# Will this change to a Trainium2 kernel pass its check?

The kernel runs 3 model parts in a row (qformer, siglip, santa) on the 8 cores of one Trainium2 chip. It is written with Tile and Bass and kept as a source tree under src/, which a build step joins into one file. The check builds it, runs it in the instruction-level simulator with the race detector on, and compares the outputs with a reference. The source before the change passes.

## The change

~~~diff
--- a/src/common/exchange.py
+++ b/src/common/exchange.py
@@ -5,36 +5,26 @@
 POOL, SP = mybir.EngineType.Pool, mybir.EngineType.SP
 class Exchanges:
     def __init__(self, k, names, shared, gated, put):
-        self.k = k
-        self.manager = k.tc.collective(replica_groups=ALL, shared_outs=[t[:] for t in shared], sems=len(names) + 1)
+        self.k, self.pauses = k, gated
+        self.manager = k.tc.collective(replica_groups=ALL, shared_outs=[t[:] for t in shared], sems=len(names))
         self.c = self.manager.__enter__()
-        *sems, self.local = self.c.sems
-        self.sem = dict(zip(names, sems))
+        self.sem = dict(zip(names, self.c.sems))
         self.gates = {n: put(f"gate_{n}", [1, 2], F32) for n in gated}
-    def _local(self, name):
-        return self.local if name in self.gates else None
-    def _sent(self, inc, sources):
-        self.c.wait_inc(self.local, inc, acquire_for_writing=sources, block_collective=True)
     def _open(self, name):
-        self.k.nc.gpsimd.memset(self.gates[name][:], 0.0)
+        for _ in range(self.pauses.get(name, -1) + 1):
+            self.k.nc.gpsimd.memset(self.gates[name][:], 0.0)
     def _send(self, name, got, given, between=None, **pattern):
-        inc = self.c.remote_dma_broadcast_einops(got, given, remote_sem=self.sem[name], local_sem=self._local(name), **pattern)
+        inc = self.c.remote_dma_broadcast_einops(got, given, remote_sem=self.sem[name], **pattern)
         self.c.wait_inc(self.sem[name], inc, acquire=[got])
         if between:
             between()
-        if name in self.gates:
-            self._sent(self.k.nc.gpsimd.remote_dma_broadcast_local_sem_inc, [given])
-            self._open(name)
+        self._open(name)
     def scatter_columns(self, name, got, given, more):
         inc = self.c.remote_dma_broadcast_einops(got, given, remote_sem=self.sem[name], rearrange="R p S f -> S p R f")
-        for i, (to, given) in enumerate(more):
-            local = self._local(name) if i == len(more) - 1 else None
-            how = dict(remote_sem=self.sem[name], local_sem=local, rearrange="R p S f -> S (R p) f")
-            inc += self.c.remote_dma_broadcast_einops(to, given, **how)
+        for to, given in more:
+            inc += self.c.remote_dma_broadcast_einops(to, given, remote_sem=self.sem[name], rearrange="R p S f -> S (R p) f")
         self.c.wait_inc(self.sem[name], inc, acquire=[got, *[to for to, _ in more]])
-        if name in self.gates:
-            self._sent(self.k.nc.gpsimd.remote_dma_broadcast_local_sem_inc, [given])
-            self._open(name)
+        self._open(name)
     def gather(self, name, got, given, between=None):
         self._send(name, got, given, between, repeat="R p f -> S p R f")
     def _to(self, arm, rank):
@@ -51,14 +41,10 @@
         for arm in self.k.tc.SwitchCoreId([POOL], n=128):
             rank = arm.logical % 8
             e = rank % 2
-            how = dict(remote_sem=self.sem[name], local_sem=self._local(name))
             for h in (1 - e, e):
-                self.c.remote_dma(got[:, e, :], given[h][:], **how, **self._to(arm, rank - e + h))
-            if name in self.gates:
-                self._sent(2 * 16, [g[:] for g in given])
+                self.c.remote_dma(got[:, e, :], given[h][:], remote_sem=self.sem[name], **self._to(arm, rank - e + h))
         self.c.wait_inc(self.sem[name], 2 * 16, acquire=[got[:]])
-        if name in self.gates:
-            self._open(name)
+        self._open(name)
     def on_first(self, engine):
         for arm in self.k.tc.SwitchCoreId([engine], n=128):
             if not arm.logical % 8:
--- a/src/schedule.py
+++ b/src/schedule.py
@@ -22,7 +22,7 @@
 from src.siglip.config import EARLY, LATE
 from src.siglip.pack import gains, pack
 from src.siglip.plan import Plan as SiglipPlan
-GATED = ("o_0", "v", "mix1", "x1_0", "y_1", "s_x0_0", "s_x1e_0", "s_ye_0", "t_q")
+GATED = dict(o_0=8, v=0, mix1=0, x1_0=8, y_1=12, s_x0_0=8, s_mix=0, s_x1l_0=8, s_ye_0=5, t_h_0=5, t_q=0)
 class Memory:
     def __init__(self, a):
         self.kept = a.region("kept", 25 * 1024)
@@ -77,7 +77,6 @@
         qformer.first_out(k, p)
         qformer.cross_queries(k, p)
         st.after("v")
-        siglip_load.loads(k, s, st)
         qformer_load.late(k, p, st)
         qformer_load.up_weights(k, p, st)
         qformer.cross_half(k, p)
@@ -85,39 +84,42 @@
         qformer_load.down_weights(k, p, st)
         qformer.second_out(k, p)
         st.after("x1_0")
-        siglip_load.out_weights(k, s, st, slice(0, 4))
+        siglip_load.loads(k, s, st)
         santa_load.half(k, st, "w_q", t.w_q, 0)
         qformer.ffn(k, p)
         pack(k, s)
         st.after("y_1")
-        siglip_load.down_weights(k, s, st)
-        siglip_load.out_rest(k, s, st)
+        siglip_load.out_weights(k, s, st, slice(0, 4))
+        santa_load.half(k, st, "w_q", t.w_q, 1)
         between(k, p, s)
         st.after("s_x0_0")
         siglip_load.out_weights(k, s, st, slice(4, 8))
-        santa_load.half(k, st, "w_q", t.w_q, 1)
         siglip_load.up_weights(k, s, st)
-        santa_load.new_weights(k, t, st)
+        siglip_load.out_rest(k, s, st)
         gains(k, s)
         siglip.attention(k, s)
         natural(k, "y0_rows", p.y0T, p.y0, 6, (6,))
         send(k, "y0", k.y0_all, p.y0)
         santa.query_weights(k, t)
+        st.after("s_mix")
+        siglip_load.down_weights(k, s, st)
         siglip.out(k, s)
-        santa.new_weights(k, t)
-        st.after("s_x1e_0")
+        siglip.late_send(k, s)
+        st.after("s_x1l_0")
         santa_load.cache(k, "k_past", t.k_nat, st)
-        santa_load.cache(k, "v_past", t.v_nat, st)
-        siglip.late_send(k, s)
+        santa_load.new_weights(k, t, st)
         siglip.early_ffn(k, s)
         st.after("s_ye_0")
-        for i in range(2):
-            santa_load.half(k, st, "w_o", t.w_o, i)
+        santa_load.cache(k, "v_past", t.v_nat, st)
         siglip.late_up(k, s)
         last(k, s, t)
+        st.after("t_h_0")
+        santa_load.half(k, st, "w_o", t.w_o, 0)
+        santa.new_weights(k, t)
         siglip.late_down(k, s, "s_down_l", (0, 1))
         santa.queries_half(k, t)
         st.after("t_q")
+        santa_load.half(k, st, "w_o", t.w_o, 1)
         for _ in k.x.on_first(SP):
             store(k, k.outs[0], k.y0_all)
         santa.turn_keys(k, t)
--- a/src/siglip/load.py
+++ b/src/siglip/load.py
@@ -5,8 +5,9 @@
 def loads(k, p, st):
     gate = st.gate
     for t, name in zip(p.w_raw, ("w_q", "w_v", "w_k")):
-        st.load(t, (t[:], blocks(k, name)), queue=k.nc.scalar)
-    st.gate = gate
+        queue = k.nc.scalar if name == "w_v" else None
+        st.gate = gate if queue else st.gate
+        st.load(t, (t[:], blocks(k, name)), queue=queue)
 def up_weights(k, p, st):
     w = blocks(k, "w_up")
     st.load(p.w_up, (p.w_up[:, :, 0:FF], w[:, :, bass.ds(k.pid * FF, FF)]), (p.w_up[:, :, FF:], w[:, :, bass.ds(k.pid * REST + 8 * FF, REST)]))
--- a/src/siglip/residual.py
+++ b/src/siglip/residual.py
@@ -25,5 +25,5 @@
     s.dve.did(nc.vector.tensor_tensor(p.xb[:], p.r[:], wide("s_b_down", 32), ALU.add))
     w = lambda j, m: p.w_up[:, j, 128 * m : min(128 * m + 128, FF + REST)]
     p.b_up.make(k, s, w, 9, "s_b_m", [(0, 4, 128, "s_b_up", 0), (4, 1, REST, "s_b_up_rest", 0)], 4)
-    warm(k, 8)
+    warm(k, 10)
 
~~~

## Review

The diff rewrites the load order in src/schedule.py and turns GATED from a tuple into a dict of pauses. This read is to find out how Memory places the regions and what st is.

~~~text
$ cat -n src/schedule.py | sed -n '1,80p'
1	from src.common.arena import BF, Arena
2	from src.common.attend import Scratch
3	from src.common.consts import Consts
4	from src.common.exchange import SP, Exchanges
5	from src.common.lines import Section
6	from src.common.norm import Norm
7	from src.common.rows_out import natural, send, store
8	from src.common.setup import more_vectors, setup
9	from src.common.stream import Stream
10	from src.common.warm import Warm
11	from src.common.vectors import Columns, Stack
12	from src.qformer import layer as qformer
13	from src.qformer import load as qformer_load
14	from src.qformer.plan import Plan as QformerPlan
15	from src.santa import layer as santa
16	from src.santa import load as santa_load
17	from src.santa import residual as santa_residual
18	from src.santa.plan import Plan as SantaPlan
19	from src.siglip import layer as siglip
20	from src.siglip import load as siglip_load
21	from src.siglip import residual as siglip_residual
22	from src.siglip.config import EARLY, LATE
23	from src.siglip.pack import gains, pack
24	from src.siglip.plan import Plan as SiglipPlan
25	GATED = ("o_0", "v", "mix1", "x1_0", "y_1", "s_x0_0", "s_x1e_0", "s_ye_0", "t_q")
26	class Memory:
27	    def __init__(self, a):
28	        self.kept = a.region("kept", 25 * 1024)
29	        self.early = a.region("early", 44544)
30	        self.outs = a.region("outs", 24576)
31	        self.siglip = a.region("siglip", 29120)
32	        self.siglip_out = a.region("siglip_out", 20736)
33	        self.work = a.region("work", 62 * 1024)
34	        self.last = self.work.again(36 * 1024)
35	class State:
36	    def __init__(self, tc, ins, outs):
37	        self.tc, self.nc, self.ins, self.outs = tc, tc.nc, ins, outs
38	        self.arena = Arena(self.nc)
39	        self.memory = m = Memory(self.arena)
40	        put = m.kept.put
41	        self.sems = {n: tc.alloc_semaphore("line_" + n) for n in ("pe", "act", "dve", "pool")}
42	        self.consts, self.norm, self.attn = Consts(self, put), Norm(put), Scratch(put)
43	        self.stack, self.stack2, self.stack3, self.stack4 = (Stack(put, f"stack{i}", n) for i, n in enumerate((3, 20, 48, 100)))
44	        columns = Columns(self.stack, self.stack2, self.stack3, self.stack4)
45	        self.col, self.wide, self.cols, self.col16 = columns.col, columns.wide, columns.cols, columns.col16
46	        self.stream, self.warm = Stream(self), Warm(put, BF)
47	        self.y0_all = self.nc.dram_tensor("y0_all", [256, 768], BF)
48	        self.y1_all = self.nc.dram_tensor("y1_all", [256, 1152], BF)
49	def between(k, p, s):
50	    with Section(k, "q_end") as sec:
51	        a = qformer.close(k, sec, p)
52	        siglip_residual.enter(k, sec, s, p.y0T, a)
53	    s.x0.send(k)
54	def last(k, s, t):
55	    with Section(k, "s_end") as sec:
56	        sec.dve.touch(s.y1T[:, :, 0:12])
57	        santa_residual.enter(k, sec, t, s.y1T, siglip.close(k, sec, s, EARLY, 0))
58	    t.h.send(k)
59	def run(tc, ins, outs):
60	    k = State(tc, ins, outs)
61	    m, st = k.memory, k.stream
62	    p, s, t = QformerPlan(m), SiglipPlan(m), SantaPlan(m)
63	    with tc.manual_schedule():
64	        halves = [*p.x, p.o, p.y, *s.halves(), t.h]
65	        names = ["k", "v", "mix1", "y0", "s_mix", "y1", "t_res", "t_q", "t_mix", "t_y", *[n for h in halves for n in h.names()]]
66	        shared = [*p.shared(), *s.shared(), *t.shared(), k.y0_all, k.y1_all]
67	        k.x = Exchanges(k, names, shared, GATED, m.kept.put)
68	        setup(k, p, lambda k, s: santa.tables(k, s, t))
69	        qformer_load.first(k, p, st)
70	        qformer_load.later_vectors(k, k.stack3)
71	        more_vectors(k, "vectors3", k.nc.sync, k.stack3)
72	        qformer.self_half(k, p)
73	        st.after("o_0")
74	        qformer_load.cross(k, p, st)
75	        extra = [*siglip_load.vectors(k, k.stack4), *santa_load.vectors(k, t, k.stack4)]
76	        more_vectors(k, "vectors4", k.nc.sync, k.stack4, extra)
77	        qformer.first_out(k, p)
78	        qformer.cross_queries(k, p)
79	        st.after("v")
80	        siglip_load.loads(k, s, st)
~~~

Lines 26-34 place the regions kept, early, outs, siglip, siglip_out and work, with last reusing work from 36 KiB on likely; lines 46 and 61 make st a Stream. This read of src/common/stream.py, imported at line 9, is to find what after and load do with gates and queues.

~~~text
$ cat -n src/common/stream.py | sed -n '1,60p'
1	SLOTS = 12
2	RUN = 768
3	def chunks(n, run=RUN):
4	    parts = -(-n // run)
5	    cuts = [n * i // parts for i in range(parts + 1)]
6	    return [slice(a, b) for a, b in zip(cuts, cuts[1:])]
7	class Stream:
8	    def __init__(self, k):
9	        self.k, self.turn, self.gate = k, 0, None
10	        self.ring = [k.tc.alloc_semaphore(f"ring{i}") for i in range(SLOTS)]
11	    def take(self):
12	        self.turn += 1
13	        return self.ring[(self.turn - 1) % SLOTS]
14	    def load(self, tensor, *parts, reads=(), run=RUN, queue=None):
15	        sem, queue = self.take(), queue or self.k.nc.sync
16	        gate, self.gate = self.gate, None
17	        tensors = [t[:] for t in (tensor, gate, *reads) if t is not None]
18	        pieces = [(v[..., c], x[..., c]) for v, x in parts for c in chunks(v.shape[-1], run)]
19	        with self.k.tc.tile_critical(name=f"load{self.turn}", done={(sem, 16 * len(pieces)): tensors}):
20	            if gate is not None:
21	                queue.keepalive_nop([queue.lower_ap(gate[:])])
22	            for view, source in pieces:
23	                queue.dma_start(out=view, in_=source).then_inc(sem, 16)
24	    def after(self, event):
25	        self.gate = self.k.x.gates[event] if isinstance(event, str) else event
~~~

Stream.load at lines 14-23 hands the gate tile and the target to tile_critical with one of 12 ring semaphores, and after at line 25 picks k.x.gates. This grep from m in line 62 is to find which regions of Memory the three plans put their tiles in.

~~~text
$ grep -rnE '\.put\(|put = |put, |\bput\b.*=|again\(|region\(|m\.(kept|early|outs|siglip|siglip_out|work|last)\b' src
src/schedule.py:28:        self.kept = a.region("kept", 25 * 1024)
src/schedule.py:29:        self.early = a.region("early", 44544)
src/schedule.py:30:        self.outs = a.region("outs", 24576)
src/schedule.py:31:        self.siglip = a.region("siglip", 29120)
src/schedule.py:32:        self.siglip_out = a.region("siglip_out", 20736)
src/schedule.py:33:        self.work = a.region("work", 62 * 1024)
src/schedule.py:34:        self.last = self.work.again(36 * 1024)
src/schedule.py:40:        put = m.kept.put
src/schedule.py:43:        self.stack, self.stack2, self.stack3, self.stack4 = (Stack(put, f"stack{i}", n) for i, n in enumerate((3, 20, 48, 100)))
src/schedule.py:46:        self.stream, self.warm = Stream(self), Warm(put, BF)
src/schedule.py:67:        k.x = Exchanges(k, names, shared, GATED, m.kept.put)
src/common/halves.py:5:    def __init__(self, put, name, cuts, width, give=None):
src/common/halves.py:23:    def __init__(self, put, name, cuts, width=32):
src/common/warm.py:3:    def __init__(self, put, dtype):
src/common/arena.py:23:    def region(self, name, size):
src/common/arena.py:38:    def again(self, offset=0):
src/common/vectors.py:3:    def __init__(self, put, name, rows, dtype=BF):
src/common/carry.py:6:    def __init__(self, put, name, n):
src/qformer/plan.py:12:        p = m.early.put
src/qformer/plan.py:19:        p = m.outs.put
src/qformer/plan.py:21:        p = m.kept.put
src/qformer/plan.py:24:        p = m.work.put
src/santa/plan.py:7:        p = m.early.again().put
src/santa/plan.py:11:        p = m.kept.put
src/santa/plan.py:14:        p = m.outs.again().put
src/santa/plan.py:16:        p = m.last.put
src/siglip/plan.py:10:        p = m.siglip.put
src/siglip/plan.py:14:        p = m.early.again(24576).put
src/siglip/plan.py:16:        p = m.siglip_out.put
src/siglip/plan.py:18:        p = m.kept.put
src/siglip/plan.py:21:        p = m.work.again().put
~~~

The grep shows that src/santa/plan.py lines 7 and 14 reuse early and outs from offset 0, line 16 uses last, and src/siglip/plan.py lines 14 and 21 reuse early from 24576 and work. This read is to find which Santa tiles, w_q, w_o, k_nat and v_nat among them, lie there and at what sizes.

~~~text
$ cat -n src/santa/plan.py | sed -n '1,50p'
1	from src.common.arena import BF, F32
2	from src.common.carry import Carried
3	from src.common.halves import Gathered
4	CUTS = (0, 9)
5	class Plan:
6	    def __init__(self, m):
7	        p = m.early.again().put
8	        self.kv_raw = p("t_kv_raw", [128, 16, 32], BF)
9	        self.kv_f32, self.w_kv = p("t_kv_f32", [128, 16, 32], F32), p("t_w_kv", [128, 9, 32], BF)
10	        self.w_q, self.w_o = ([p(f"t_{n}{i}", [128, 8, 256], BF) for i in range(2)] for n in ("w_q", "w_o"))
11	        p = m.kept.put
12	        self.row = p("t_row", [1, 256], BF)
13	        self.pick, self.mask = p("t_pick", [128, 12], BF), p("t_mask", [12, 192], BF)
14	        p = m.outs.again().put
15	        self.k_nat, self.v_nat = p("t_k_nat", [80, 12, 4, 128], BF), p("t_v_nat", [80, 12, 4, 128], BF)
16	        p = m.last.put
17	        self.kT = p("t_kT", [128, 12 * 321 + 48], BF)
18	        self.res_give, self.res_got = p("t_res_give", [128, 16 * 12], BF), p("t_res_got", [128, 8, 24], BF)
19	        self.h = Gathered(p, "t_h", CUTS, 12)
20	        self.b_q, self.b_kv = Carried(p, "c_t_q", 2), Carried(p, "c_t_kv", 1)
21	        self.q_give, self.q_got = p("t_q_give", [128, 8, 24], BF), p("t_q_got", [128, 24, 24], BF)
22	        self.kv_give, self.k_new, self.v_new = p("t_kv_give", [32, 8, 12], BF), p("t_k_new", [128, 12], BF), p("t_v_new", [128, 12], BF)
23	        self.v_rows, self.p_new = p("t_v_rows", [12, 128], BF), p("t_p_new", [12, 192], BF)
24	        self.pT = p("t_pT", [81, 4, 192], BF)
25	        self.rows = p("t_rows", [128, 2, 322], BF)
26	        self.mix_give, self.mix_all = p("t_mix_give", [128, 192], BF), p("t_mix_all", [128, 11, 192], BF)
27	        self.y, self.y_all = p("t_y", [96, 256], BF), p("t_y_all", [96, 8, 256], BF)
28	    def shared(self):
29	        return [self.res_got, *self.h.all, self.q_got, self.k_new, self.v_new, self.mix_all, self.y_all]
~~~

The grep over src put the Q-Former tiles of src/qformer/plan.py at lines 12, 19, 21 and 24 in early, outs, kept and work. This read is to find their sizes, so that the bytes that the Santa and SigLIP tiles take over can be worked out.

~~~text
$ cat -n src/qformer/plan.py | sed -n '1,60p'
1	from src.common.arena import BF, F32
2	from src.common.attend import Rings
3	from src.common.carry import Carried
4	from src.common.halves import Gathered, Scattered
5	SELF = Rings(rows=(0, 1), shifted=(2, 3), sums=(5,), outputs=(4,))
6	CROSS = Rings(rows=(0, 1), shifted=(2, 3), sums=(5,), outputs=(4, 6))
7	TURN = (7, 0, 1, 2)
8	KEYS, VALUES = (6, 5), (4, 1)
9	CUTS = (0, 6)
10	class Plan:
11	    def __init__(self, m):
12	        p = m.early.put
13	        self.w_q, self.w_k, self.w_v, self.w_cq = (p(n, [128, 6, 128], BF) for n in ("w_q", "w_k", "w_v", "w_cq"))
14	        self.x_nat = [p("x_nat0", [96, 768], BF), p("x_nat1", [80, 768], BF), p("x_nat2", [80, 768], BF)]
15	        self.x_own = p("x_own", [32, 768], BF)
16	        self.mem_nat = [p("mem_nat0", [128, 4, 768], BF), p("mem_nat1", [128, 4, 640], BF)]
17	        self.w_ck, self.w_cv = (p(n, [128, 11, 192], BF) for n in ("w_ck", "w_cv"))
18	        self.memT = p("memT", [128, 11, 512], BF)
19	        p = m.outs.put
20	        self.w_o, self.w_co = p("w_o", [128, 1, 768], BF), p("w_co", [128, 8, 768], BF)
21	        p = m.kept.put
22	        self.y0T = p("y0T", [128, 6, 32], BF)
23	        self.y0 = p("y0", [32, 768], BF)
24	        p = m.work.put
25	        self.w_up = p("w_up", [128, 6, 384], BF)
26	        self.w_down = p("w_down", [128, 3, 768], BF)
27	        self.xT = p("xT", [128, 6, 256], BF)
28	        self.row_v = p("q_row_v", [1, 128], BF)
29	        self.masked_bias = p("masked_bias", [128, 2], F32)
30	        self.b_cq, self.b_up, self.b_co = Carried(p, "c_b_cq", 1), Carried(p, "c_b_up", 3), Carried(p, "c_b_co", 6)
31	        self.qz = p("qz", [128, 3, 128], BF)
32	        self.kT = p("kT", [128, 2, 512], BF)
33	        self.v = p("v", [128, 2, 4 * 128], BF)
34	        self.kT_self = p("kT_self", [128, 256], BF)
35	        self.v_self = p("v_self", [128, 2, 128], BF)
36	        self.k_give, self.v_give = ([p(f"{n}_give{h}", [128, 512], BF) for h in range(2)] for n in "kv")
37	        self.mix_give = p("mix_give", [128, 8, 32], BF)
38	        self.mix_got = p("mix_got", [128, 8, 32], BF)
39	        self.o = Scattered(p, "o", CUTS)
40	        self.xb = p("xb", [128, 6, 32], F32)
41	        self.r = p("r", [128, 6, 32], F32)
42	        x0 = Gathered(p, "x0", CUTS, 32)
43	        self.x = [x0, Gathered(p, "x1", CUTS, 32, x0.give)]
44	        self.hid = p("hid", [128, 3, 256], BF)
45	        self.y = Scattered(p, "y", (0, 4, 6))
46	    def shared(self):
47	        return [self.kT, self.v, self.mix_got, *self.o.got, *self.x[0].all, *self.x[1].all, *self.y.got]
~~~

The grep over src put the SigLIP tiles of src/siglip/plan.py at lines 10, 14, 16, 18 and 21 in siglip, early from 24576, siglip_out, kept and work. This read is to find their sizes and the halves that s.halves() adds to the list in line 64 of src/schedule.py.

~~~text
$ cat -n src/siglip/plan.py | sed -n '1,60p'
1	from src.common.arena import BF, F32
2	from src.common.attend import Rings
3	from src.common.carry import Carried
4	from src.common.halves import Gathered, Scattered
5	from src.siglip.config import FF, REST, WIDTH
6	IN_CUTS = (0, 6)
7	ATTEND = Rings(rows=(0, 1, 7), shifted=(2, 3), sums=(5,), outputs=(6, 4))
8	class Plan:
9	    def __init__(self, m):
10	        p = m.siglip.put
11	        self.w_qkv = p("s_w_qkv", [128, 9, 4, 108], BF)
12	        self.w_up = p("s_w_up", [128, 9, FF + REST], BF)
13	        self.w_down = p("s_w_down", [128, 5, 1152], BF)
14	        p = m.early.again(24576).put
15	        self.w_raw = [p(f"s_raw_{n}", [128, 9, 144], BF) for n in ("q", "v", "k")]
16	        p = m.siglip_out.put
17	        self.w_o = [p("s_w_o0", [128, 4, 1152], BF), p("s_w_o1", [128, 5, 1152], BF)]
18	        p = m.kept.put
19	        self.y1T = p("s_y1T", [128, 9, 32], BF)
20	        self.y1 = p("s_y1", [32, 1152], BF)
21	        p = m.work.again().put
22	        self.x0 = Gathered(p, "s_x0", IN_CUTS, 32)
23	        self.x1 = [Gathered(p, f"s_x1{g}", (0, 9), w) for g, w in zip("el", WIDTH)]
24	        self.mix_got = p("s_mix_got", [128, 9, 32], BF)
25	        self.b_pack, self.b_up = Carried(p, "c_s_pack", 4), Carried(p, "c_s_up", 5)
26	        self.qk = p("s_qk", [108, 4, 256], BF)
27	        self.v = p("s_v", [128, 2, 144], BF)
28	        self.mix_give, self.ext_give = p("s_mix_give", [128, 8, 32], BF), p("s_ext_give", [16, 8, 32], BF)
29	        self.r = p("s_r", [128, 9, 32], F32)
30	        self.xb = p("s_xb", [128, 9, 32], F32)
31	        self.hid = [p(f"s_hid_{g}", [128, 5, 8 * w], BF) for g, w in zip("el", WIDTH)]
32	        self.y = [Scattered(p, f"s_y{g}", (0, 9), w) for g, w in zip("el", WIDTH)]
33	    def halves(self):
34	        return [self.x0, *self.x1, *self.y]
35	    def shared(self):
36	        return [*self.x0.all, *self.x1[0].all, *self.x1[1].all, self.mix_got, *self.y[0].got, *self.y[1].got]
~~~

The plans show overlaps, among them: 4096-byte Santa w_q and w_o halves over Q-Former w_v, w_cq, x_nat, x_own and mem_nat, s_raw over w_ck, w_cv and memT, k_nat and v_nat over w_o and w_co. Open hazards: overwritten tiles, sends without local semaphore, ring slots of 12, kept bytes, gate order. This grep asks how many ring turns each load function takes.

~~~text
$ grep -rnE 'st\.load\(|stream|\.take\(|st\.after\(|\.gates|^def .*\bst\b|for .* in .*:$.*load|\.gate\b' src
src/schedule.py:9:from src.common.stream import Stream
src/schedule.py:46:        self.stream, self.warm = Stream(self), Warm(put, BF)
src/schedule.py:61:    m, st = k.memory, k.stream
src/schedule.py:73:        st.after("o_0")
src/schedule.py:79:        st.after("v")
src/schedule.py:84:        st.after("mix1")
src/schedule.py:87:        st.after("x1_0")
src/schedule.py:92:        st.after("y_1")
src/schedule.py:96:        st.after("s_x0_0")
src/schedule.py:108:        st.after("s_x1e_0")
src/schedule.py:113:        st.after("s_ye_0")
src/schedule.py:120:        st.after("t_q")
src/common/rows_out.py:2:from src.common.stream import chunks
src/common/stream.py:9:        self.k, self.turn, self.gate = k, 0, None
src/common/stream.py:15:        sem, queue = self.take(), queue or self.k.nc.sync
src/common/stream.py:16:        gate, self.gate = self.gate, None
src/common/stream.py:25:        self.gate = self.k.x.gates[event] if isinstance(event, str) else event
src/common/setup.py:5:    nc, c, act, sp, take = k.nc, k.consts, k.nc.scalar, k.nc.sync, k.stream.take
src/common/setup.py:38:    parts, sem = [*stack.parts, *[x for _, *xs in extra for x in xs]], k.stream.take()
src/common/exchange.py:13:        self.gates = {n: put(f"gate_{n}", [1, 2], F32) for n in gated}
src/common/exchange.py:15:        return self.local if name in self.gates else None
src/common/exchange.py:19:        self.k.nc.gpsimd.memset(self.gates[name][:], 0.0)
src/common/exchange.py:25:        if name in self.gates:
src/common/exchange.py:35:        if name in self.gates:
src/common/exchange.py:57:            if name in self.gates:
src/common/exchange.py:60:        if name in self.gates:
src/qformer/load.py:32:def first(k, p, st):
src/qformer/load.py:34:    st.load(p.w_o, (p.w_o[:, 0, :], k.ins["qformer_w_o"][own_columns(k.pid), :]))
src/qformer/load.py:37:        st.load(t, (t[:], src[:, :, cols]))
src/qformer/load.py:38:    st.load(p.w_ck, (p.w_ck[:], blocks(k, "w_ck")))
src/qformer/load.py:39:    st.load(p.x_own, (p.x_own[0:12, :], x[bass.ds(k.pid * 12, 12), :]), (p.x_own[12:32, :], x[bass.ds(k.pid * 20 + 96, 20), :]))
src/qformer/load.py:40:def cross(k, p, st):
src/qformer/load.py:41:    st.load(p.w_cv, (p.w_cv[:], blocks(k, "w_cv")))
src/qformer/load.py:42:    st.load(p.w_cq, (p.w_cq[:], blocks(k, "w_cq")[:, :, own_columns(k.pid)]))
src/qformer/load.py:43:def out_weights(k, name, t, st):
src/qformer/load.py:45:    st.load(t, *[(t[:, e::2, :], src[64 * e : 64 * e + 128, :, :]) for e in range(2)])
src/qformer/load.py:46:def late(k, p, st):
src/qformer/load.py:48:def up_weights(k, p, st):
src/qformer/load.py:49:    st.load(p.w_up, (p.w_up[:], blocks(k, "w_up")))
src/qformer/load.py:50:def down_weights(k, p, st):
(59 lines in all)
~~~

The grep shows one ring turn per load in src/qformer/load.py, but cut the Santa and SigLIP rows, so those turns remain open. The weightier question comes from the deleted local_sem and acquire_for_writing in src/common/exchange.py: where in lib is it decided how a source sent without a local semaphore is treated?

~~~text
$ grep -rnE 'local_sem|acquire_for_writing' lib/concourse
(library or docs, not printed)
~~~

That grep pointed to lib/concourse/kernels/custom_comms/mesh.py line 100; the rule in full was not shown. santa.new_weights moves behind last() in src/schedule.py, while santa_residual.enter runs inside last(). Which lines write and read w_kv, kv_raw and b_kv?

~~~text
$ grep -rnE 'w_kv|kv_raw|kv_f32|b_kv|new_weights|kv_give|s_x1l|late_send|def cache|w_q\[|t_w_q|k_nat|v_nat' src
src/schedule.py:100:        santa_load.new_weights(k, t, st)
src/schedule.py:107:        santa.new_weights(k, t)
src/schedule.py:109:        santa_load.cache(k, "k_past", t.k_nat, st)
src/schedule.py:110:        santa_load.cache(k, "v_past", t.v_nat, st)
src/schedule.py:111:        siglip.late_send(k, s)
src/qformer/self_attention.py:15:    n = pe.did(chain(nc, qps, [(p.w_q[:, j, :], p.xT[:, j, :]) for j in range(6)]))
src/santa/layer.py:23:def new_weights(k, p):
src/santa/layer.py:24:    with Section(k, "t_new_weights") as s:
src/santa/layer.py:25:        projections.new_weights(k, s, p, 5)
src/santa/layer.py:31:        s.dve.touch(p.q_give[:, :, 0:12], p.kv_give)
src/santa/layer.py:34:    k.x.scatter_columns("t_q", p.q_got[:, 8:16, :], p.q_give[:], [(p.k_new[:], p.kv_give[0:16]), (p.v_new[:], p.kv_give[16:32])])
src/santa/projections.py:7:    return p.w_q[j // 8][:, j % 8, :]
src/santa/projections.py:12:def new_weights(k, s, p, bank):
src/santa/projections.py:14:    p.b_kv.make(k, s, lambda j, i: p.kv_raw[:, j, :], 16, "t_b_a", [(0, 1, 32, "t_b_kv", 0)], bank)
src/santa/projections.py:15:    s.dve.did(nc.vector.tensor_tensor(p.kv_f32[:], p.kv_raw[:], k.wide("t_g_a", 32), ALU.mult))
src/santa/projections.py:17:    s.dve.did(nc.vector.tensor_tensor(p.w_kv[:, 0:7, :], p.kv_f32[:, 0:7, :], p.kv_f32[:, 9:16, :], ALU.add))
src/santa/projections.py:18:    s.dve.did(nc.vector.tensor_copy(p.w_kv[:, 7:9, :], p.kv_f32[:, 7:9, :]))
src/santa/projections.py:24:    marks.append(s.pe.did(chain(nc, ps[2], [(p.w_kv[:, j, :], p.h.block(j)) for j in range(9)])))
src/santa/projections.py:30:    c = s.dve.did(nc.vector.tensor_scalar(p.kv_give[:], views[2], p.b_kv.col(0, 0, 32), None, ALU.add))
src/santa/projections.py:32:    s.hand(p.kv_give, c)
src/santa/plan.py:8:        self.kv_raw = p("t_kv_raw", [128, 16, 32], BF)
src/santa/plan.py:9:        self.kv_f32, self.w_kv = p("t_kv_f32", [128, 16, 32], F32), p("t_w_kv", [128, 9, 32], BF)
src/santa/plan.py:15:        self.k_nat, self.v_nat = p("t_k_nat", [80, 12, 4, 128], BF), p("t_v_nat", [80, 12, 4, 128], BF)
src/santa/plan.py:20:        self.b_q, self.b_kv = Carried(p, "c_t_q", 2), Carried(p, "c_t_kv", 1)
src/santa/plan.py:22:        self.kv_give, self.k_new, self.v_new = p("t_kv_give", [32, 8, 12], BF), p("t_k_new", [128, 12], BF), p("t_v_new", [128, 12], BF)
src/santa/attention.py:63:            chain(nc, o[:, here], [(p.v_nat[:, seq, i, :], p.pT[0:80, i, here]) for i in range(4)], start=seq == 0, stop=False)
src/santa/load.py:3:def cache(k, name, t, st):
src/santa/load.py:6:def new_weights(k, p, st):
src/santa/load.py:7:    st.load(p.kv_raw, *[(p.kv_raw[:, :, 16 * n : 16 * n + 16], blocks(k, name)) for n, name in enumerate(("w_k", "w_v"))])
src/santa/load.py:16:        stack.add("t_b_kv", i["santa_" + name][:], 1, 16, start=16 * n)
src/santa/keys.py:11:                ins = nc.tensor.transpose(ps[:, b, at : at + 80], p.k_nat[0:80, 3 * g + b, i, :], k.consts.ident[0:80, 0:80])
src/siglip/layer.py:30:def late_send(k, p):
~~~

src/santa/projections.py writes w_kv at lines 17-18 and reads it at line 24, and names b_kv at lines 14 and 30; kv_raw is loaded at src/santa/load.py line 7. GATED grows from nine to eleven gates in kept. Which sizes in src/common count toward the room for two more?

~~~text
$ grep -rnE 'put\(|def put|p\(f?"|put = |raise|assert|def __init__|align|size|self\.(at|end|used|next)|alloc' src/common
src/common/turn.py:4:    assert n * rows <= 1024
src/common/turn.py:11:    assert n <= 8
src/common/norm.py:7:    def __init__(self, put):
src/common/norm.py:8:        self.cen, self.out, self.sq = put("n_cen", [128, 288], F32), put("n_out", [128, 288], F32), put("n_sq", [128, 288], BF)
src/common/norm.py:9:        self.near, self.rstd = put("n_near", [128, 288], BF), put("n_rstd", [128, 32], F32)
src/common/halves.py:5:    def __init__(self, put, name, cuts, width, give=None):
src/common/halves.py:7:        self.give = give or [put(f"{name}_give{i}", [128, hi - lo, width], BF) for i, (lo, hi) in enumerate(spans(cuts))]
src/common/halves.py:8:        self.all = [put(f"{name}_all{i}", [128, 8, (hi - lo) * width], BF) for i, (lo, hi) in enumerate(spans(cuts))]
src/common/halves.py:23:    def __init__(self, put, name, cuts, width=32):
src/common/halves.py:25:        self.give, self.got = ([put(f"{name}_{n}{i}", [128, 8, width * (hi - lo)], BF) for i, (lo, hi) in enumerate(spans(cuts))] for n in ("give", "got"))
src/common/warm.py:3:    def __init__(self, put, dtype):
src/common/warm.py:4:        self.source = put("warm", [128, 512], dtype)
src/common/arena.py:7:    def __init__(self, nc):
src/common/arena.py:10:        self.slab = nc.alloc_sbuf_tensor("slab", [128, SLAB], mybir.dt.uint8)
src/common/arena.py:12:        self.psum = [nc.alloc_psum_tensor(f"bank{i}", [128, 512], F32) for i in range(8)]
src/common/arena.py:19:        assert end <= SLAB, f"{name} ends at {end}, past the slab"
src/common/arena.py:20:        t = self.nc.alloc_sbuf_tensor_at(name, list(shape), dtype, offset=self.base + offset)
src/common/arena.py:23:    def region(self, name, size):
src/common/arena.py:24:        r = Region(self, name, self.top, size)
src/common/arena.py:25:        self.top += size
src/common/arena.py:26:        assert self.top <= SLAB, f"{name} ends at {self.top}"
src/common/arena.py:32:    def __init__(self, arena, name, start, size):
src/common/arena.py:33:        self.arena, self.name, self.start, self.size, self.top = arena, name, start, size, start
src/common/arena.py:34:    def put(self, name, shape, dtype):
src/common/arena.py:36:        assert self.top <= self.start + self.size, f"{name} ends at {self.top - self.start} of {self.size} in {self.name}"
src/common/arena.py:39:        return Region(self.arena, self.name, self.start + offset, self.size - offset)
src/common/lines.py:3:    def __init__(self, engine, sem):
src/common/lines.py:21:    def __init__(self, k, name):
src/common/stream.py:8:    def __init__(self, k):
src/common/stream.py:10:        self.ring = [k.tc.alloc_semaphore(f"ring{i}") for i in range(SLOTS)]
src/common/consts.py:6:    def __init__(self, k, put):
src/common/consts.py:7:        self.ones, self.twos, self.ident = (put(n, [128, 128], BF) for n in ("ones", "twos", "ident"))
src/common/consts.py:8:        self.epses = put("epses", [128, 2], F32)
src/common/vectors.py:3:    def __init__(self, put, name, rows, dtype=BF):
src/common/vectors.py:4:        self.rows, self.used, self.at, self.parts = rows, 0, {}, []
src/common/vectors.py:5:        self.raw = put(name + "_raw", [rows, 128], dtype)
src/common/vectors.py:6:        self.cols, self.cols16 = put(name + "_cols", [128, rows], F32), put(name + "_cols16", [128, rows], BF)
src/common/vectors.py:8:        if name not in self.at:
src/common/vectors.py:10:            self.at[name] = (self.used, n)
src/common/vectors.py:11:            self.used += n
(55 lines in all)
~~~

The cut output gives most kept sizes but not Scratch, so kept room stays open; src/common/arena.py line 36 asserts the end of a region. w_kv and b_kv in src/santa/projections.py now lie closer to queries_half, which reads them. How does Section in src/common/lines.py order touch, hand and the other engines?

~~~text
$ cat -n src/common/lines.py | sed -n '1,60p'
1	import re
2	class Line:
3	    def __init__(self, engine, sem):
4	        self.engine, self.sem, self.n = engine, sem, 0
5	    def did(self, ins):
6	        ins.then_inc(self.sem, 1)
7	        self.n += 1
8	        return self, self.n
9	    def wait(self, *marks):
10	        for line, n in marks:
11	            self.engine.wait_ge(line.sem, n)
12	    def touch(self, *places):
13	        for place in places:
14	            first = [slice(0, 1)] * (len(place.shape) - 1) + [slice(0, 2)]
15	            self.did(self.engine.memzero(place[tuple(first)]))
16	        self.settle()
17	    def settle(self):
18	        if self.n:
19	            self.engine.wait_ge(self.sem, self.n)
20	class Section:
21	    def __init__(self, k, name):
22	        self.k, self.name, self.done, self.handed = k, name, {}, set()
23	        nc = k.nc
24	        engines = {"pe": nc.tensor, "act": nc.scalar, "dve": nc.vector, "pool": nc.gpsimd}
25	        self.pe, self.act, self.dve, self.pool = (Line(e, k.sems[n]) for n, e in engines.items())
26	        self.lines = self.pe, self.act, self.dve, self.pool
27	    def hand(self, tensor, *marks):
28	        tensor = self.k.arena.psum[tensor] if isinstance(tensor, int) else tensor
29	        for line, n in marks:
30	            self.done.setdefault((line.sem, n), []).append(tensor[:])
31	        self.handed.add(tensor.name)
32	    def counted(self, sem, total, *tensors):
33	        self.done[(sem, total)] = [t[:] for t in tensors]
34	        self.handed.update(t.name for t in tensors)
35	    def __enter__(self):
36	        self.guard = self.k.tc.tile_critical(name=self.name, done=self.done)
37	        self.guard.__enter__()
38	        return self
39	    def __exit__(self, kind, value, trace):
40	        if kind is None:
41	            tensors = self.k.arena.tensors
42	            for line in self.lines:
43	                if not line.n:
44	                    continue
45	                body = " ".join(str(i) for i in self.k.nc.cur_bb.bb.instructions if str(i.engine) == str(line.engine.engine))
46	                named = dict.fromkeys(re.findall(r"sym_ap\(([^)]*)\)", body))
47	                rest = [tensors[n][:] for n in named if n in tensors and n not in self.handed]
48	                self.done.setdefault((line.sem, line.n), []).extend(rest)
49	        return self.guard.__exit__(kind, value, trace)
~~~

Section builds tile_critical at line 36 and enters it at line 37, and at lines 42-48 extends done by the named tensors that were not handed. Order across sections likely rests on done. Open is the source of a send without local_sem; the grep pointed to lib/concourse/kernels/custom_comms/mesh.py lines 100 and 109. Does Tile hold back later writers of it?

~~~text
$ cat -n lib/concourse/kernels/custom_comms/mesh.py | sed -n '84,143p'
(library or docs, not printed)
~~~

mesh.py lines 100-102 speak of the mesh transfer documented there, issued without tile_critical: Tile puts its lane semaphore into each instruction, and reuse of the source is ordered as for a plain DMA. Lines 107-111 treat the source of a ReduceScatter apart. Scratch in kept, the bodies of src/siglip/layer.py and the Santa ring turns were not read. Does the check on the changed kernel agree?

## Verdict

1. The change drops the shared local semaphore, opens each gate by one memset plus its pause count of further ones, and reorders weight loads, siglip.late_send and santa.new_weights.
2. Source overwrite: acquire_for_writing named the sources of gated sends, in scatter_columns the last one only. For the mesh transfer that mesh.py documents, without tile_critical and apart from the ReduceScatter, lines 100-102 say that Tile's lane semaphore orders source reuse, so this is likely closed for these sends.
3. Memory: most moved loads come later. w_q half 1 comes earlier, at y_1. With packed sizes it takes early bytes 7744-11840 (1024+2048+576+4096 before it), over x_nat1, x_nat2 and x_own, likely read long before. s_raw starts at 24576, beyond the end of w_o, 3648+4*4096=20032. k_nat and v_nat replace w_o and w_co later than before.
4. Gate order: in siglip_load.loads w_q and w_v each take the gate; w_k follows w_q on sync (stream.py lines 15-23). The diff puts late_send ahead of the new s_x1l_0 gate and keeps down_weights ahead of early_ffn, so no cycle shows.
5. Late reads: projections.py writes w_kv at lines 17-18 and reads it at line 24; new_weights still precedes queries_half. The order across sections likely rests on the tensors in Section's done.
6. Open: Scratch's share of kept, with two more gates of 8 bytes each before padding (arena.py line 36 asserts); ring turns in the Santa and SigLIP loads; siglip/layer.py. The kept size weighs most, but the likely outcome is a pass.

Forecast: passes.

## The check

~~~text
tile_stack_qformer_siglip_santa.py: 44 modules, 1644 lines
Relative error of output 0 in the simulator: 3.554e-03
Relative error of output 1 in the simulator: 4.890e-03
Relative error of output 2 in the simulator: 5.670e-03
1 passed
~~~

## What the pass rests on

The changed kernel passed with relative errors of 3.554e-03, 4.890e-03 and 5.670e-03, and the pass names no cause. Both the load of kv_raw and its consumer santa.new_weights moved in the change. Which instruction of src/santa/projections.py reads kv_raw first?

~~~text
$ cat -n src/santa/projections.py | sed -n '1,36p'
1	from concourse import mybir
2	from src.common.matmul import chain
3	from src.siglip.pack import add, scale
4	ALU = mybir.AluOpType
5	ACT = mybir.ActivationFunctionType
6	def w_q(p, j):
7	    return p.w_q[j // 8][:, j % 8, :]
8	def query_weights(k, s, p, bank):
9	    p.b_q.make(k, s, lambda j, i: w_q(p, j)[:, 128 * i : 128 * i + 128], 16, "t_b_a", [(0, 2, 128, "t_b_q", 0)], bank)
10	    s.act.wait((s.pe, s.pe.n))
11	    add(k, s, "t_g_a", lambda j: w_q(p, j), 9, 7, scale(k, s, "t_g_a", lambda j: w_q(p, j), 9, 7, 6))
12	def new_weights(k, s, p, bank):
13	    nc = k.nc
14	    p.b_kv.make(k, s, lambda j, i: p.kv_raw[:, j, :], 16, "t_b_a", [(0, 1, 32, "t_b_kv", 0)], bank)
15	    s.dve.did(nc.vector.tensor_tensor(p.kv_f32[:], p.kv_raw[:], k.wide("t_g_a", 32), ALU.mult))
16	    s.dve.settle()
17	    s.dve.did(nc.vector.tensor_tensor(p.w_kv[:, 0:7, :], p.kv_f32[:, 0:7, :], p.kv_f32[:, 9:16, :], ALU.add))
18	    s.dve.did(nc.vector.tensor_copy(p.w_kv[:, 7:9, :], p.kv_f32[:, 7:9, :]))
19	def queries(k, s, p):
20	    nc = k.nc
21	    ps = [k.arena.bank(bank)[0:rows, 0:96] for bank, rows in ((4, 128), (5, 128), (2, 32))]
22	    views = [t.rearrange("p (c b) -> p c b", b=12) for t in ps]
23	    marks = [s.pe.did(chain(nc, ps[h], [(w_q(p, j)[:, 128 * h : 128 * h + 128], p.h.block(j)) for j in range(9)])) for h in range(2)]
24	    marks.append(s.pe.did(chain(nc, ps[2], [(p.w_kv[:, j, :], p.h.block(j)) for j in range(9)])))
25	    s.dve.wait(marks[0])
26	    a = s.dve.did(nc.vector.tensor_scalar(p.q_give[:, :, 0:12], views[0], p.b_q.col(0), None, ALU.add))
27	    s.act.wait(marks[1])
28	    b = s.act.did(nc.scalar.activation(p.q_give[:, :, 12:24], views[1], ACT.Identity, bias=p.b_q.col(1)))
29	    s.dve.wait(marks[2])
30	    c = s.dve.did(nc.vector.tensor_scalar(p.kv_give[:], views[2], p.b_kv.col(0, 0, 32), None, ALU.add))
31	    s.hand(p.q_give, a, b)
32	    s.hand(p.kv_give, c)
~~~

Lines 14 and 15 of src/santa/projections.py both take kv_raw. The load stands ahead of the section in src/schedule.py. Does the kernel fail once the kv_raw load stands behind santa.new_weights?

The change moves both the kv_raw load and its consumer santa.new_weights, so safety likely rests on the load standing ahead of the consumer in src/schedule.py. With the load placed after santa.new_weights, lines 14 and 15 of src/santa/projections.py should read bytes 0-1024 of early, which Q-Former w_q (bytes 0-1536, src/qformer/plan.py line 13) held. The simulator should report a read of another tensor's bytes, with no deadlock.

~~~diff
--- a/src/schedule.py
+++ b/src/schedule.py
@@ -107,7 +107,6 @@
         siglip.late_send(k, s)
         st.after("s_x1l_0")
         santa_load.cache(k, "k_past", t.k_nat, st)
-        santa_load.new_weights(k, t, st)
         siglip.early_ffn(k, s)
         st.after("s_ye_0")
         santa_load.cache(k, "v_past", t.v_nat, st)
@@ -116,6 +115,7 @@
         st.after("t_h_0")
         santa_load.half(k, st, "w_o", t.w_o, 0)
         santa.new_weights(k, t)
+        santa_load.new_weights(k, t, st)
         siglip.late_down(k, s, "s_down_l", (0, 1))
         santa.queries_half(k, t)
         st.after("t_q")
~~~

Bad read: the build should succeed, then the simulator should stop on t_kv_raw in the t_new_weights section, likely with a message such as "potentially conflicting with" that names Q-Former w_q, or "uninitialized".

~~~text
tile_stack_qformer_siglip_santa.py: 44 modules, 1644 lines
E   concourse.bass_interp.WorkerFailure: Worker process crashed during simulation: 1 (exit code 1), 2 (exit code 1), 3 (exit code 1), 5 (exit code 1), 6 (exit code 1), 7 (exit code 1), 8 (exit code 1)
E   Worker 1 raised RuntimeError: Attempt to read data for sbuf tensor timed_kernel/t_kv_raw_199 (id: 112) accessed memory that's potentially conflicting with
E     - timed_kernel/w_q_120 (debug: Some(OpDebugInfo(OpDebugInfoData { op_name: None, tensorizer_id: None, filename: Some("tile_stack_qformer_siglip_santa.py"), lineno: Some(23), bass_funcname: Some("common_arena__Arena.at"), kernel_name: Some("test_tile_stack_qformer_siglip_santa:timed_kernel"), 
E    [len(self.mem_ids) = 154]
E   caused by RuntimeError: in instruction I-3153: OpDebugInfo(OpDebugInfoData { op_name: None, tensorizer_id: None, filename: Some("tile_stack_qformer_siglip_santa.py"), lineno: Some(47), bass_funcname: Some("common_matmul__chain"), kernel_name: Some("test_tile_stack_qformer_siglip_santa:timed_kernel"), 
E   (The other workers' errors are in this exception's `raised`, and on stderr.)
1 failed
~~~

## Why

The changed kernel passed, with relative errors from 3.554e-03 to 5.670e-03. In src/schedule.py the change moves the load of t_kv_raw to after the k_past load and its consumer, santa.new_weights, to after last(); the load still stands ahead of the consumer. With that load alone moved behind santa.new_weights, the check failed: worker 1's read of t_kv_raw conflicted with Q-Former's w_q, in an instruction of common_matmul__chain, likely from b_kv.make at line 14 of src/santa/projections.py. Both tiles start at offset 0 of early. The runs do not isolate the removed local semaphore, the new gates and pauses, or the other moved loads.

To carry away: with the t_kv_raw load ahead of santa.new_weights the kernel held, and with it behind, the read conflicted with another tensor's bytes.

Read before the verdict: src/schedule.py:1-80, src/common/stream.py:1-60, src/santa/plan.py:1-50, src/qformer/plan.py:1-60, src/siglip/plan.py:1-60, src/common/lines.py:1-60, lib/concourse/kernels/custom_comms/mesh.py:84-143.
